# Will this change to a Trainium2 kernel pass its check?

The kernel runs 3 model parts in a row (jina, sd15, granite350) on the 8 cores of one Trainium2 chip. It is written with Tile and Bass and kept as a source tree under src/, which a build step joins into one file. The check builds it, runs it in the instruction-level simulator with the race detector on, and compares the outputs with a reference. The source before the change passes.

## The change

~~~diff
--- a/src/schedule.py
+++ b/src/schedule.py
@@ -75,9 +75,9 @@
     u = j_attend.units(k.jina.crit, 0) + j_attend.units(k.jina.rest, 3)
     steps = (j_attend.scores, j_attend.weigh, j_attend.invert, j_attend.turn, j_attend.mix)
     return [lambda i, *bank, f=f: f(k, u[i], *bank) for f in steps]
-def _keys(k, keys, n, bank, at=0):
-    for _ in range(n):
-        keys.send((bank, at))
+def _keys(k, n, *banks):
+    for i in range(n):
+        k.keys.send(banks[i % len(banks)])
 def _drip(drip, n):
     for _ in range(n):
         next(drip, None)
@@ -87,7 +87,7 @@
     s, x, r, b, c = _units(k)
     k.keys = g_keys.drip(k)
     next(k.keys)
-    turn = lambda n: lambda: _keys(k, k.keys, n, ps.P1, 512)
+    turn = lambda n: lambda: _keys(k, n, (ps.b4, 0), (ps.b5, 0))
     s(0, ps.P0), s(1, ps.P1), x(0, ps.P0), x(1, ps.P1), s(2, ps.P0), r(0), r(1), b(0), x(2, ps.P0)
     c(0), b(1), r(2), c(1), b(2), c(2)
     exchange.scatter(k, crit.mix_in[:], crit.mix[:])
@@ -100,7 +100,9 @@
     exchange.gather(k, k.sd15.cross[:], k.sd15.pack[:], "side")
     ffn.table(k, ffn.TANH)
     j_mixer.add_bias(k, crit)
-    r(3), b(3), s(4, ps.P0), x(4, ps.P0), c(3), turn(6)(), s(5, ps.P0), x(5, ps.P0)
+    r(3), b(3), s(4, ps.P0), x(4, ps.P0), c(3)
+    _keys(k, 6, (ps.P1, 512), (ps.b6, 0))
+    s(5, ps.P0), x(5, ps.P0)
     s_load.feed(k, crit.all)
     g_load.past_keys(k, 1, None)
     banks = (ps.P1[:, 0:512], 0), (ps.P1[:, 512:1024], 1), (ps.b6[:], 2)
@@ -115,7 +117,7 @@
     t, ps, rest, crit = k.sd15, k.ps, k.jina.rest, k.jina.crit
     every, sums = t.all[:, :, 0:160], t.sums[:, :, 0:160]
     s, x, r, b, c = _units(k)
-    turn = lambda n: lambda: _keys(k, k.keys, n, ps.P1, 512)
+    turn = lambda n: lambda: _keys(k, n, (ps.b4, 0), (ps.b5, 0))
     _norm(k, s_own.first_job(k, crit.y_t), turn(2), turn(1))
     exchange.gather(k, every, t.h[:].rearrange(FLAT))
     r(6), b(6), s(7, ps.P0), x(7, ps.P0), c(6), s(8, ps.P0), x(8, ps.P0), r(7), b(7), c(7)
@@ -138,7 +140,7 @@
     s_cross.add_bias(k, "sd15_b_co")
     s_cross.scores(k)
     ffn.table(k, ffn.TANH)
-    _keys(k, k.keys, 2, ps.P0)
+    _keys(k, 2, (ps.b4, 0), (ps.b5, 0))
     s_cross.values(k)
     ffn.table(k, ffn.LOGS)
     s_cross.project(k)
@@ -167,7 +169,7 @@
     drip(6)
     ffn.table(k, ffn.LOGS)
     norm.rms(k, g_project.job(k, "a"))
-    _keys(k, k.keys, 2, ps.P0)
+    _keys(k, 2, (ps.b4, 0), (ps.b5, 0))
     g_project.project(k)
     drip(6)
     ffn.table(k, ffn.TANH)
~~~

## Review

The change sends key drips, so far in ps.P1 column 512 and ps.P0, to ps.b4, ps.b5 and ps.b6; three of the six at line 103 stay in ps.P1. What does _keys in src/schedule.py send for each drip?

~~~text
$ cat -n src/schedule.py | sed -n '1,80p'
1	from src.common import consts, exchange, ffn, norm, rows_out, vectors
2	from src.common.ctx import Ctx
3	from src.common.warm import warm
4	from src.granite import attend as g_attend
5	from src.granite import config as granite
6	from src.granite import feed as g_feed
7	from src.granite import keys as g_keys
8	from src.granite import load as g_load
9	from src.granite import plan as g_plan
10	from src.granite import project as g_project
11	from src.jina import attend as j_attend
12	from src.jina import config as jina
13	from src.jina import load as j_load
14	from src.jina import mixer as j_mixer
15	from src.jina import plan as j_plan
16	from src.jina import qkv as j_qkv
17	from src.sd15 import config as sd15
18	from src.sd15 import cross as s_cross
19	from src.sd15 import feed as s_feed
20	from src.sd15 import load as s_load
21	from src.sd15 import memory as s_memory
22	from src.sd15 import own as s_own
23	from src.sd15 import plan as s_plan
24	FLAT = "p m r -> p (m r)"
25	def run(tc, ins, outs):
26	    k = Ctx(tc, ins, outs)
27	    k.const = consts.place(k.arena)
28	    k.jina = j_plan.place(k.arena)
29	    k.sd15 = s_plan.place(k.arena, k.jina)
30	    k.granite = g_plan.place(k.arena, k.jina)
31	    k.vec_rows = vectors.table(jina.VECTORS, sd15.VECTORS + granite.VECTORS)
32	    with tc.manual_schedule():
33	        _begin(k)
34	        _jina(k)
35	        _sd15(k)
36	        _granite(k)
37	def _norm(k, job, gap, rest):
38	    norm.center(k, job)
39	    gap()
40	    norm.finish(k, job)
41	    rest()
42	def _begin(k):
43	    name = lambda layer: [n for n, _ in layer]
44	    t, ps = k.jina, k.ps
45	    j_load.keys(k)
46	    consts.make(k)
47	    k.dve.memset(k.sd15.wcq[:, :, 640:688], 0.0)
48	    k.dve.memset(t.wo_c[64:128], 0.0)
49	    for p in (t.crit, t.rest):
50	        k.dve.memset(p.mix[:], 0.0)
51	    k.pid = k.sp.partition_id()
52	    k.parity = k.sp.snap(k.pid & 1)
53	    j_load.positions(k)
54	    consts.load_own(k)
55	    j_load.others(k)
56	    vectors.load(k, name(jina.VECTORS)[:3], "act")
57	    ffn.table(k, ffn.LOGS)
58	    warm(k, ps.b7, 10)
59	    vectors.load(k, name(jina.VECTORS)[3:], "sp")
60	    j_qkv.turn(k)
61	    j_qkv.keys(k)
62	    consts.spread_own(k, ps.b6)
63	    j_attend.gaps(k)
64	    vectors.make(k, 0, ps.b7)
65	    j_load.own(k)
66	    s_load.memory(k)
67	    s_load.own(k, None)
68	    vectors.load(k, name(sd15.VECTORS + granite.VECTORS), "sp")
69	    g_keys.shift_table(k)
70	    s_load.cross(k, None)
71	    j_qkv.project(k)
72	    j_attend.biases(k)
73	    g_load.past_keys(k, 0, None)
74	def _units(k):
75	    u = j_attend.units(k.jina.crit, 0) + j_attend.units(k.jina.rest, 3)
76	    steps = (j_attend.scores, j_attend.weigh, j_attend.invert, j_attend.turn, j_attend.mix)
77	    return [lambda i, *bank, f=f: f(k, u[i], *bank) for f in steps]
78	def _keys(k, keys, n, bank, at=0):
79	    for _ in range(n):
80	        keys.send((bank, at))
~~~

Lines 74 to 80 show that _keys sends one (bank, at) pair per key drip. The calls around each changed drip stand below line 80. Which banks do they pass, and in what order do they run?

~~~text
$ cat -n src/schedule.py | sed -n '78,157p'
78	def _keys(k, keys, n, bank, at=0):
79	    for _ in range(n):
80	        keys.send((bank, at))
81	def _drip(drip, n):
82	    for _ in range(n):
83	        next(drip, None)
84	def _jina(k):
85	    t, ps = k.jina, k.ps
86	    crit = t.crit
87	    s, x, r, b, c = _units(k)
88	    k.keys = g_keys.drip(k)
89	    next(k.keys)
90	    turn = lambda n: lambda: _keys(k, k.keys, n, ps.P1, 512)
91	    s(0, ps.P0), s(1, ps.P1), x(0, ps.P0), x(1, ps.P1), s(2, ps.P0), r(0), r(1), b(0), x(2, ps.P0)
92	    c(0), b(1), r(2), c(1), b(2), c(2)
93	    exchange.scatter(k, crit.mix_in[:], crit.mix[:])
94	    j_mixer.own_rows(k)
95	    s_memory.make(k)
96	    s(3, ps.P0), x(3, ps.P0)
97	    j_mixer.project(k, crit)
98	    _norm(k, j_mixer.job(k, crit, "a"), lambda: warm(k, ps.P1, 3, 512), lambda: warm(k, ps.P1, 2, 512))
99	    exchange.gather(k, crit.all[:], crit.x1_b[:].rearrange(FLAT))
100	    exchange.gather(k, k.sd15.cross[:], k.sd15.pack[:], "side")
101	    ffn.table(k, ffn.TANH)
102	    j_mixer.add_bias(k, crit)
103	    r(3), b(3), s(4, ps.P0), x(4, ps.P0), c(3), turn(6)(), s(5, ps.P0), x(5, ps.P0)
104	    s_load.feed(k, crit.all)
105	    g_load.past_keys(k, 1, None)
106	    banks = (ps.P1[:, 0:512], 0), (ps.P1[:, 512:1024], 1), (ps.b6[:], 2)
107	    ffn.whole(k, j_mixer.net(k, crit), (ps.P1, ps.b6), banks)
108	    ffn.table(k, ffn.LOGS)
109	    exchange.scatter(k, crit.sums[:], crit.all[:])
110	    r(4), r(5), b(4), s(6, ps.P0), x(6, ps.P0), c(4), b(5), c(5)
111	    vectors.make(k, 1, ps.b6)
112	    j_mixer.total(k, crit)
113	    _norm(k, j_mixer.job(k, crit, "m"), turn(2), turn(1))
114	def _sd15(k):
115	    t, ps, rest, crit = k.sd15, k.ps, k.jina.rest, k.jina.crit
116	    every, sums = t.all[:, :, 0:160], t.sums[:, :, 0:160]
117	    s, x, r, b, c = _units(k)
118	    turn = lambda n: lambda: _keys(k, k.keys, n, ps.P1, 512)
119	    _norm(k, s_own.first_job(k, crit.y_t), turn(2), turn(1))
120	    exchange.gather(k, every, t.h[:].rearrange(FLAT))
121	    r(6), b(6), s(7, ps.P0), x(7, ps.P0), c(6), s(8, ps.P0), x(8, ps.P0), r(7), b(7), c(7)
122	    s_own.residual(k, crit.y_t)
123	    s_own.scores(k)
124	    r(8), b(8), c(8)
125	    g_load.weights(k, "q", t.qk)
126	    s_own.values(k)
127	    exchange.scatter(k, sums, every)
128	    exchange.scatter(k, rest.mix_in[:], rest.mix[:], "side")
129	    rows_out.turn(k, crit.y_t, crit.y, 6, 32, ps.P0)
130	    j_mixer.project(k, rest)
131	    norm.center(k, j_mixer.job(k, rest, "a"))
132	    g_load.weights(k, "kvo", t.sums)
133	    s_cross.total(k)
134	    norm.center(k, s_cross.job(k, "c"))
135	    norm.finish(k, j_mixer.job(k, rest, "a"))
136	    norm.finish(k, s_cross.job(k, "c"))
137	    exchange.gather(k, rest.all[:], rest.x1_b[:].rearrange(FLAT), "side")
138	    s_cross.add_bias(k, "sd15_b_co")
139	    s_cross.scores(k)
140	    ffn.table(k, ffn.TANH)
141	    _keys(k, k.keys, 2, ps.P0)
142	    s_cross.values(k)
143	    ffn.table(k, ffn.LOGS)
144	    s_cross.project(k)
145	    g_keys.rotation(k)
146	    k.drip = ffn.drip(k, j_mixer.net(k, rest))
147	    drip = lambda n: lambda: _drip(k.drip, n)
148	    _norm(k, s_cross.job(k, "m"), drip(3), drip(3))
149	    exchange.gather(k, every, t.h[:].rearrange(FLAT))
150	    rows_out.send(k, "j_crit", crit.y, 32, 768, k.outs[0][0:256, :])
151	    ffn.table(k, ffn.TANH)
152	    s_cross.add_bias(k, "sd15_b_down")
153	    j_mixer.add_bias(k, rest)
154	    drip(7)()
155	    g_load.past_values(k, 0, 3, t.all)
156	    ffn.whole(k, s_feed.net(k), (ps.P1, ps.b6, ps.b7), ((ps.b7[:], 0), (ps.P1[:, 0:512], 0), (ps.P1[:, 512:1024], 1)))
157	    exchange.scatter(k, sums, every)
~~~

Lines 84 to 157 show drips after c(3), in _norm gaps at lines 113 and 119, and at line 141. The remainder of _granite is not shown yet. Which banks and steps surround the drip after g_project.job at line 170?

~~~text
$ cat -n src/schedule.py | sed -n '157,215p'
157	    exchange.scatter(k, sums, every)
158	    drip(12)()
159	    g_load.past_values(k, 3, 4, t.sums)
160	    g_load.weights(k, ("gate", "up", "down"), None)
161	    s_feed.total(k)
162	def _granite(k):
163	    t, ps, rest, crit = k.granite, k.ps, k.jina.rest, k.jina.crit
164	    every, sums = t.all[:, :, 0:128], t.sums[:, :, 0:128]
165	    drip = lambda n: _drip(k.drip, n)
166	    g_project.start(k, k.sd15.y_t)
167	    drip(6)
168	    ffn.table(k, ffn.LOGS)
169	    norm.rms(k, g_project.job(k, "a"))
170	    _keys(k, k.keys, 2, ps.P0)
171	    g_project.project(k)
172	    drip(6)
173	    ffn.table(k, ffn.TANH)
174	    g_attend.scores(k)
175	    drip(5)
176	    g_attend.weights(k)
177	    drip(3)
178	    g_attend.values(k)
179	    rows_out.turn(k, k.sd15.y_t, k.sd15.y, 5, 32, ps.P0)
180	    ffn.table(k, ffn.LOGS)
181	    drip(3)
182	    g_feed.out_project(k)
183	    norm.rms(k, g_project.job(k, "m"))
184	    exchange.gather(k, every, t.h[:].rearrange(FLAT))
185	    drip(60)
186	    exchange.scatter(k, rest.sums[:], rest.all[:], "side")
187	    rows_out.send(k, "s", k.sd15.y, 32, 640, k.outs[1][:, :])
188	    ffn.table(k, ffn.TANH)
189	    ffn.whole(k, g_feed.net(k), (ps.P1, ps.b6, ps.b7), ((ps.b6[:], 0), (ps.b7[:], 0)))
190	    exchange.scatter(k, sums, every)
191	    ffn.table(k, ffn.LOGS)
192	    warm(k, ps.P1, 5)
193	    g_feed.total(k)
194	    rows_out.turn(k, t.y_t, t.y, 8, 16, ps.P1)
195	    rows_out.send(k, "g", t.y, 16, 1024, k.outs[2][:, :], parity=False, stream=None)
196	    j_mixer.total(k, rest)
197	    norm.layer(k, j_mixer.job(k, rest, "m"))
198	    rows_out.turn(k, rest.y_t, rest.y, 6, 64, ps.P0)
199	    rows_out.send(k, "j_rest", rest.y, 64, 768, k.outs[0][256:768, :])
~~~

Lines 157 to 199 show the drip at line 170 between norm.rms and g_project.project. The drip body is not shown yet; line 88 of src/schedule.py names g_keys.drip. What does g_keys.drip do with the bank and column it receives?

~~~text
$ cat -n src/granite/keys.py | sed -n '1,80p'
1	import numpy as np
2	from concourse import mybir
3	from src.common import mm, vectors
4	from src.common.section import Section
5	ALU = mybir.AluOpType
6	def drip(k):
7	    t, eye = k.granite, k.const.eye
8	    bank, at = yield
9	    for i in range(16):
10	        past, keys, first = t.past[i // 4], t.keys[i // 4], 4 * (i % 4)
11	        with Section(k, "g_keys", past, keys, eye, bank) as s:
12	            for j in range(4):
13	                last = mm.turn(k, bank[:, at + 128 * j : at + 128 * j + 128], past[:, first + j, :], eye[:])
14	            n = s.pe(last)
15	            dst, src = keys[:, first : first + 4, :].rearrange("p i c -> p (i c)"), bank[:, at : at + 512]
16	            if i % 2:
17	                k.act.wait_ge(s.PE, n)
18	                s.act(k.act.copy(out=dst, in_=src))
19	            else:
20	                k.dve.wait_ge(s.PE, n)
21	                s.dve(k.dve.tensor_copy(out=dst, in_=src))
22	        bank, at = yield
23	def shift_table(k):
24	    shift = np.zeros((128, 128), np.float32)
25	    for e in range(128):
26	        shift[e, e + 32 if e % 64 < 32 else e - 32] = 1.0 if e % 64 < 32 else -1.0
27	    table = k.nc.inline_tensor(shift, name="shift_table")
28	    k.stream.load("g_load_shift", [(k.granite.shift, k.granite.shift[:], table[:, :])])
29	def rotation(k):
30	    t, c = k.granite, k.const
31	    cos, sin = (vectors.column(k, f"granite350_{x}") for x in ("cos", "sin"))
32	    with Section(k, "g_rotation", t.rot, t.shift, t.q2, c.eye, c.vec[1]) as s:
33	        d = s.dve(k.dve.tensor_scalar(out=t.shift[:], in0=t.shift[:], scalar1=sin, scalar2=None, op0=ALU.mult))
34	        k.dve.wait_ge(s.DVE, d)
35	        s.dve(k.dve.scalar_tensor_tensor(out=t.rot[:], in0=c.eye[:], scalar=cos, in1=t.shift[:], op0=ALU.mult, op1=ALU.add))
36	        s.dve(k.dve.memset(t.q2[:], 0.0))
~~~

Lines 8 to 22 run sixteen sections of four PE turns and one copy that alternates between ACT and DVE by job number, each section naming the whole bank. Hazards: live contents of b4, b5, b6 at lines 103, 113, 119, 141 and 170. The lines read so far did not show the yields of ffn.drip. At which points does ffn.drip yield with unread sums in b4 or b5?

~~~text
$ cat -n src/common/ffn.py | sed -n '79,130p'
79	def _leave(k, s, net, tiles, bank, at, on_act):
80	    src = bank[:, 0 : net.n * len(tiles)].rearrange("p (m r i) -> p m r i", m=len(tiles), r=8)
81	    dst = net.out[:, tiles[0] : tiles[-1] + 1]
82	    if at:
83	        (k.act if on_act else k.dve).wait_ge(s.PE, at)
84	    if on_act:
85	        return s.act(k.act.mul(dst, src, 0.5))
86	    return s.dve(k.dve.tensor_scalar(out=dst, in0=src, scalar1=0.5, scalar2=None, op0=ALU.mult))
87	def drip(k, net):
88	    ps = k.ps
89	    for m in range(len(net.widths)):
90	        for weights, bank in ((net.gate, ps.b4), (net.up, ps.b5)):
91	            lo, w = sum(net.widths[:m]), net.widths[m]
92	            for f in range(net.tiles):
93	                with Section(k, "ffn_drip", net.every, weights, bank) as s:
94	                    s.pe(k.pe.matmul(bank[0:w], lhsT=weights[:, f, lo : lo + w], rhs=net.x(f), start=f == 0, stop=f == net.tiles - 1, skip_group_check=True))
95	                yield
96	        _drip_gate(k, net, m)
97	        _drip_up(k, net, m)
98	    for m in range(net.tiles):
99	        bank = (ps.b4, ps.b5)[m % 2]
100	        for unit in range(len(net.widths)):
101	            with Section(k, "ffn_drip", net.hid[unit], net.down, bank) as s:
102	                s.pe(_sums(k, net, unit, (m,), bank[:]))
103	            yield
104	        with Section(k, "ffn_leave", net.every, bank) as s:
105	            _leave(k, s, net, (m,), bank[:], None, m % 2 == 0)
106	def _drip_gate(k, net, m):
107	    g, q, u = net.tmp[m % len(net.tmp)]
108	    with Section(k, "ffn_gate", g, q, u, vectors.tile_of(k, f"{net.name}_b_gate"), k.ps.b4) as s:
109	        _gate(k, s, net, m, k.ps.b4[:], None)
110	def _drip_up(k, net, m):
111	    with Section(k, "ffn_up", *net.tmp[m % len(net.tmp)], net.hid[m], vectors.tile_of(k, f"{net.name}_b_up"), k.ps.b5) as s:
112	        _up(k, s, net, m, k.ps.b5[:], None, None, None)
113	def total(k, parts, out):
114	    return mm.acc(k, out, ((k.const.eye[:], parts[:, r, :]) for r in range(8)))
~~~

Lines 87 to 105 of ffn.py keep gate sums in b4 and up sums in b5 across yields until both chains end; lines 146 to 170 draw that drip before the key drip. What do mm.turn and mm.acc write, with which start and stop flags?

~~~text
$ cat -n src/common/mm.py | sed -n '1,60p'
1	def acc(k, out, pairs):
2	    pairs = list(pairs)
3	    for i, (a, b) in enumerate(pairs):
4	        last = k.pe.matmul(out, lhsT=a, rhs=b, start=i == 0, stop=i == len(pairs) - 1)
5	    return last
6	def turn(k, out, src, eye):
7	    return k.pe.matmul(out, lhsT=src, rhs=eye, start=True, stop=True)
~~~

The position of ffn.drip at line 170 depends on net.tiles and net.widths of the rest net, built in src/jina/mixer.py. What values does net.widths have, and what do add_bias, project and job place in P1, P0, b5 and b6?

~~~text
$ cat -n src/jina/mixer.py | sed -n '1,70p'
1	from types import SimpleNamespace
2	from concourse import mybir
3	from src.common import ffn, mm, vectors
4	from src.common.section import Section
5	from src.jina.config import D, EPS, TILES
6	ACT, ALU = mybir.ActivationFunctionType, mybir.AluOpType
7	def banks(k, p):
8	    return (k.ps.P1, k.ps.b6) if p.part.first == 0 else (k.ps.P0, k.ps.b5)
9	def own_rows(k):
10	    t, bank, eye = k.jina, k.ps.P1, k.const.eye
11	    with Section(k, "j_own", t.xo, t.xo_t, bank, eye, k.const.vec[0]) as s:
12	        for m in range(TILES):
13	            last = mm.turn(k, bank[:, 128 * m : 128 * m + 96], t.xo[:, 128 * m : 128 * m + 128], eye[0:96, 0:96])
14	        n = s.pe(last)
15	        k.dve.wait_ge(s.PE, n)
16	        view = bank[:, 0:768].rearrange("p (m r) -> p m r", m=TILES)[:, :, 0:96]
17	        s.dve(k.dve.tensor_tensor(out=t.xo_t[:], in0=view, in1=vectors.columns(k, "jina_b_o", TILES, 96), op=ALU.add))
18	def _added(k, s, p, n, base):
19	    rows = p.part.rows
20	    view = banks(k, p)[0][:, 0 : TILES * rows].rearrange("p (m r) -> p m r", m=TILES)
21	    k.dve.wait_ge(s.PE, n)
22	    for out in (p.z_b, p.z):
23	        d = s.dve(k.dve.tensor_tensor(out=out[:], in0=view, in1=base, op=ALU.add))
24	        s.out(s.DVE, d, out)
25	def project(k, p):
26	    t, rows, half = k.jina, p.part.rows, p.part.half
27	    wide, _ = banks(k, p)
28	    first = 0 if p.part.first == 0 else 32
29	    with Section(k, "j_project", t.wo_ab, t.wo_c, t.xo_t, p.mix_in, wide) as s:
30	        for m in range(TILES):
31	            cols = slice(128 * m, 128 * m + 128)
32	            ab = ((t.wo_ab[:, g, cols], p.mix_in[:, 2 * g : 2 * g + 2, 0:half]) for g in range(4))
33	            c = ((t.wo_c[:, g, cols], p.mix_in[:, 2 * g : 2 * g + 2, half : 2 * half]) for g in range(4))
34	            last = mm.acc(k, wide[:, rows * m : rows * m + rows], (*ab, *c))
35	        _added(k, s, p, s.pe(last), t.xo_t[:, :, first : first + rows])
36	def job(k, p, x):
37	    outs = [(p.x1_b[:], p.x1_b), (p.x1[:], p.x1)] if x == "a" else [(p.y_t[:], p.y_t)]
38	    return SimpleNamespace(
39	        z=p.z[:], z_b=p.z_b[:], src=(p.z, p.z_b), bank=banks(k, p)[1], t=p, tiles=TILES, n=p.part.rows, dim=D,
40	        gain=f"jina_g_{x}", bias=f"jina_b_{x}", eps=EPS, outs=outs,
41	    )
42	def add_bias(k, p):
43	    with Section(k, "j_bias_down", p.x1, k.const.vec[0]) as s:
44	        s.dve(k.dve.tensor_tensor(out=p.x1[:], in0=p.x1[:], in1=vectors.columns(k, "jina_b_down", TILES, p.part.rows), op=ALU.add))
45	def total(k, p):
46	    wide, _ = banks(k, p)
47	    with Section(k, "j_total", p.sums, p.x1, wide, k.const.eye) as s:
48	        _added(k, s, p, s.pe(ffn.total(k, p.sums, wide[:, 0 : TILES * p.part.rows])), p.x1[:])
49	def net(k, p):
50	    t = k.jina
51	    x = p.all[:].rearrange("p r (m i) -> p m r i", m=TILES)
52	    return SimpleNamespace(
53	        name="jina", act="gelu", tiles=TILES, widths=(128, 128, 128), n=8 * p.part.rows, x=lambda f: x[:, f], every=p.all,
54	        gate=t.w_gate, up=t.w_up, down=t.w_down, tmp=p.big, hid=p.hid, out=x,
55	    )
~~~

mixer.py line 53 gives three widths of 128, and line 8 gives norm banks b6 for crit and b5 for rest; add_bias uses no bank. TILES is not shown yet. Which attend steps leave contents in b4, b5 or b6 for a later step around lines 103, 113 and 119?

~~~text
$ cat -n src/jina/attend.py | sed -n '24,100p'
24	    ]
25	def scores(k, u, bank):
26	    t = k.jina
27	    rows = slice(64, 128) if u.c == 1 else slice(0, 64)
28	    q, key = (t.q_c, t.k_c) if u.c == 2 else (t.q_ab, t.k_ab)
29	    with Section(k, "j_scores", q, key, bank) as s:
30	        for lo, hi in ((0, 512), (512, 768)):
31	            last = k.pe.matmul(bank[:, lo:hi], lhsT=q[rows, 128 * u.slot : 128 * u.slot + 128], rhs=key[rows, lo:hi], start=True, stop=True)
32	        s.pe(last)
33	def weigh(k, u, bank):
34	    t, b = k.jina, u.b
35	    both = lambda ap: ap.rearrange("p (a j) -> p a j", a=2)
36	    with Section(k, "j_weigh", t.bias[u.c], t.s[b], t.low[b]) as s:
37	        d = s.dve(k.dve.tensor_tensor_reduce(
38	            out=both(t.s[b][:]), in0=both(bank[:, 0:768]), in1=t.bias[u.c][:, :, window(u.slot)],
39	            scale=-1.0, scalar=3.0e38, op0=ALU.add, op1=ALU.min, accum_out=t.low[b][:],
40	        ))
41	        s.out(s.DVE, d, bank)
42	        k.act.wait_ge(s.DVE, d)
43	        a = s.act(k.act.activation(out=t.p[b][:], in_=t.s[b][:], func=ACT.Exp, bias=t.low[b][:], scale=-1.0, accum_out=t.sum[b][:]))
44	        s.out(s.ACT, a, t.p[b], t.sum[b])
45	def invert(k, u):
46	    t, b, diag = k.jina, u.b, k.jina.diag[u.d]
47	    with Section(k, "j_invert", t.sum[b], t.inv[b], diag, k.const.eye) as s:
48	        d = s.dve(k.dve.reciprocal(out=t.inv[b][:], in_=t.sum[b][:]))
49	        k.dve.wait_ge(s.DVE, d)
50	        s.dve(k.dve.tensor_scalar(out=diag[:], in0=k.const.eye[:], scalar1=t.inv[b][:], scalar2=None, op0=ALU.mult))
51	def turn(k, u):
52	    t, b, b4, b5, pt, diag = k.jina, u.b, k.ps.b4, k.ps.b5, k.jina.pt[u.d], k.jina.diag[u.d]
53	    with Section(k, "j_turn", pt) as s:
54	        at = lambda j: slice(128 * j, 128 * j + 128)
55	        for j in range(4):
56	            last = mm.turn(k, b4[:, at(j)], t.p[b][:, at(j)], diag[:])
57	        n = s.pe(last)
58	        k.act.wait_ge(s.PE, n)
59	        a = s.act(k.act.copy(out=pt[:, 0:512], in_=b4[:]))
60	        for j in range(2):
61	            last = mm.turn(k, b5[:, at(j)], t.p[b][:, at(4 + j)], diag[:])
62	        n = s.pe(last)
63	        s.out(s.PE, n, t.p[b], diag)
64	        k.dve.wait_ge(s.PE, n)
65	        d = s.dve(k.dve.tensor_copy(out=pt[:, 512:768], in_=b5[:, 0:256]))
66	        s.out(s.ACT, a, b4)
67	        s.out(s.DVE, d, b5)
68	def mix(k, u):
69	    t, p, pt, half = k.jina, u.p, k.jina.pt[u.d], u.p.part.half
70	    bank = k.ps.b5 if u.c == 2 else k.ps.b7
71	    rows = slice(64, 128) if u.c == 1 else slice(0, 64)
72	    out = bank[0:64, 384:512] if u.c == 2 else bank[rows, 0:128]
73	    with Section(k, "j_mix", t.v, bank, *([k.const.vec[0], p.mix] if u.c else [])) as s:
74	        n = s.pe(mm.acc(k, out, ((t.v[:, j, 64 * u.c : 64 * u.c + 64], pt[:, 128 * j : 128 * j + 128]) for j in range(6))))
75	        s.out(s.PE, n, pt)
76	        if u.c == 0:
77	            return
78	        blocks = 128 // half
79	        dst = p.mix[:, blocks * u.i : blocks * (u.i + 1), :]
80	        split = lambda ap: ap.rearrange("p (s i) -> p s i", i=half)
81	        if u.c == 1:
82	            k.act.wait_ge(s.PE, n)
83	            s.act(k.act.activation(out=dst[:, :, 0:half], in_=split(bank[:, 0:128]), func=ACT.Identity, bias=vectors.column(k, "jina_b_v", 0, 128)))
84	        else:
85	            k.dve.wait_ge(s.PE, n)
86	            bias = vectors.column(k, "jina_b_v", 1, 64)
87	            s.dve(k.dve.tensor_scalar(out=dst[0:64, :, half : 2 * half], in0=split(out), scalar1=bias, scalar2=None, op0=ALU.add))
~~~

attend.py lines 53 to 67 fill and read b4 and b5 inside one section in turn, and lines 73 to 87 do so with b5 for the c equal to 2 mix; the c equal to 0 mix leaves rows in b7, which the change does not touch. At line 141 the drip stands between s_cross.scores and s_cross.values. Which banks carry contents between these two?

~~~text
$ cat -n src/sd15/cross.py | sed -n '1,80p'
1	from types import SimpleNamespace
2	from concourse import mybir
3	from src.common import ffn, mm, softmax, vectors
4	from src.common.section import Section
5	from src.sd15.config import D, EPS, HEADS, MEM, ROWS, SCALE, TILES, WIDTH
6	ALU = mybir.AluOpType
7	FLAT = TILES * ROWS
8	def _added(k, s, y, n):
9	    t = k.sd15
10	    k.dve.wait_ge(s.PE, n)
11	    view = y.rearrange("p (m r) -> p m r", m=TILES)
12	    d = s.dve(k.dve.tensor_tensor(out=t.z_b[:], in0=view, in1=t.x[:], op=ALU.add))
13	    s.out(s.DVE, d, t.z_b)
14	    k.dve.wait_ge(s.DVE, d)
15	    s.dve(k.dve.tensor_tensor(out=t.x[:], in0=view, in1=t.x[:], op=ALU.add))
16	def job(k, x):
17	    t = k.sd15
18	    return SimpleNamespace(
19	        z=t.x[:], z_b=t.z_b[:], src=(t.x, t.z_b), bank=k.ps.b6, t=t, tiles=TILES, n=ROWS, dim=D, gain=f"sd15_g_{x}",
20	        bias=f"sd15_b_{x}", eps=EPS, outs=[(t.h[:], t.h)],
21	    )
22	def add_bias(k, name):
23	    t = k.sd15
24	    with Section(k, "s_bias", t.x, k.const.vec[1]) as s:
25	        s.dve(k.dve.tensor_tensor(out=t.x[:], in0=t.x[:], in1=vectors.columns(k, name, TILES, ROWS), op=ALU.add))
26	def total(k):
27	    t, bank = k.sd15, k.ps.P1
28	    with Section(k, "s_total_own", t.sums, t.x, k.const.eye, bank) as s:
29	        _added(k, s, bank[:, 0:FLAT], s.pe(ffn.total(k, t.sums[:, :, 0:FLAT], bank[:, 0:FLAT])))
30	def _head(ap, h):
31	    return ap[:, ROWS * h : ROWS * h + ROWS]
32	def scores(k):
33	    t, ps = k.sd15, k.ps
34	    one, two = ps.P1[:, 0:512], ps.P1[:, 512:1024]
35	    with Section(k, "s_cross", t.h, t.wcq, t.cross, t.cross_q, t.low, t.neg, t.sum, t.inv, k.const.eye, ps.P1) as s:
36	        for h in range(HEADS):
37	            last = mm.acc(k, _head(one, h), ((t.wcq[:, f, WIDTH * h : WIDTH * h + 128], t.h[:, f, :]) for f in range(TILES)))
38	        n = s.pe(last)
39	        k.act.wait_ge(s.PE, n)
40	        a = s.act(k.act.copy(out=t.cross_q[:], in_=one[0:WIDTH, 0 : HEADS * ROWS]))
41	        k.pe.wait_ge(s.ACT, a)
42	        for h in range(HEADS):
43	            g, j = divmod(h, 4)
44	            last = k.pe.matmul(two[32 * j : 32 * j + 32, MEM * g : MEM * g + MEM], lhsT=_head(t.cross_q, h), rhs=t.cross[0:WIDTH, h, 0:MEM], start=True, stop=True, tile_position=(0, 32 * j))
45	        n = s.pe(last)
46	        a, d = softmax.rows(k, s, two[:, 0 : 2 * MEM].rearrange("p (g n) -> p g n", g=2), t.p[:, :, 0:MEM], t, 2, SCALE, n)
47	        s.out(s.ACT, a, t.p)
48	        s.out(s.DVE, d, *t.diag)
49	def values(k):
50	    t, ps = k.sd15, k.ps
51	    mix = ps.P1[0:WIDTH, 0 : HEADS * ROWS]
52	    with Section(k, "s_cross_values", t.cross, t.cross_mix, t.p, t.pt, *t.diag, ps.P1, ps.b6) as s:
53	        for g in range(2):
54	            last = mm.turn(k, ps.b6[:, 128 * g : 128 * g + 128], t.p[:, g, 0:MEM], t.diag[g][:])
55	        n = s.pe(last)
56	        k.act.wait_ge(s.PE, n)
57	        a = s.act(k.act.copy(out=t.pt[:, 0], in_=ps.b6[:, 0:256]))
58	        k.pe.wait_ge(s.ACT, a)
59	        for h in range(HEADS):
60	            last = k.pe.matmul(_head(mix, h), lhsT=t.cross[:, h, MEM : MEM + WIDTH], rhs=t.pt[:, 0, 32 * h : 32 * h + 32], start=True, stop=True)
61	        n = s.pe(last)
62	        k.act.wait_ge(s.PE, n)
63	        s.act(k.act.copy(out=t.cross_mix[:], in_=mix))
64	def project(k):
65	    t, bank = k.sd15, k.ps.P1
66	    with Section(k, "s_project", t.wco, t.cross_mix, t.x, bank) as s:
67	        for m in range(TILES):
68	            last = mm.acc(k, bank[:, ROWS * m : ROWS * m + ROWS], ((t.wco[:, h, 128 * m : 128 * m + 128], t.cross_mix[:, ROWS * h : ROWS * h + ROWS]) for h in range(HEADS)))
69	        _added(k, s, bank[:, 0:FLAT], s.pe(last))
~~~

cross.py lines 32 to 63 use P1 and b6 and none of b4 or b5 between scores and values. For line 170 the count of draws on the rest net matters. The draws on k.drip before line 170 stand at lines 148, 154, 158 and 167: 3+3+7+12+6 = 31. What does src/jina/config.py give for TILES?

~~~text
$ cat -n src/jina/config.py | sed -n '1,40p'
1	HEADS4, ALL = ("core_a", "core_b"), ("core_a", "core_b", "hbm")
2	D, TILES, HIDDEN, HEAD = 768, 6, 384, 64
3	EPS = 1e-05
4	SHARDS = {
5	    **{f"jina_w_{x}": (None, HEADS4) for x in "qkv"},
6	    **{f"jina_b_{x}": (HEADS4,) for x in "qkv"},
7	    "jina_slope": (HEADS4,),
8	    **{f"jina_w_{x}": (None, ALL) for x in ("gate", "up")},
9	    **{f"jina_b_{x}": (ALL,) for x in ("gate", "up")},
10	    "jina_w_down": (ALL, None),
11	}
12	VECTORS = [
13	    *((f"jina_b_{x}", (128, 64)) for x in "qkv"),
14	    *((f"jina_{x}", (128,) * 6) for x in ("b_o", "g_a", "b_a", "b_down", "g_m", "b_m")),
15	    *((f"jina_b_{x}", (128,) * 3) for x in ("gate", "up")),
16	]
17	class Part:
18	    def __init__(self, name, first, count, slots):
19	        self.name, self.first, self.count, self.slots = name, first, count, slots
20	        self.rows, self.half = count // 8, count // 16
21	CRIT = Part("crit", 0, 256, (0,))
22	REST = Part("rest", 256, 512, (1, 2))
~~~

TILES is 6, so 31 = 2*12+6+1: at line 170 b4 holds the unread third gate sum and b5 the first of six up terms. A group check might refuse it. Do the docs say what refuses a matmul or a read in an unfinished accumulation group?

~~~text
$ grep -rnE 'group_check|accumulation group|[Ss]tart=True|start=False|open group|zero region' docs
(library or docs, not printed)
~~~

The grep pointed to memories/02-psum.md, whose lines 166 to 173 treat the cases in which the simulator raises. Does a matmul with skip_group_check=True open a group that a later checked turn would meet in b5?

~~~text
$ cat -n docs/trainium-docs/memories/02-psum.md | sed -n '154,174p'
(library or docs, not printed)
~~~

Line 169 of 02-psum.md says a skipping matmul opens no group, so ffn_drip in b5 makes no checked turn raise. The drip at line 170 lands on the ffn.drip banks with gate sum m=2 unread. Does the check report wrong values rather than an error?

## Verdict

1. Of sixteen key jobs (6+3+3+2+2 sends) in P0 and P1, the change moves thirteen to b4, b5 or, at line 103, b6; the other three at line 103 stay in P1.
2. Lines 103, 113, 119: attend.py 53-87 consumes b4 and b5 inside j_turn and j_mix; mixer.py 42-44 uses no bank. Closed for these steps.
3. Line 141: cross.py 32-63 uses P1 and b6, and k.drip is created only at line 146. Closed.
4. Line 170 fires. ffn.py 90-97 keeps gate sums in b4 and up sums in b5 across yields until both chains end. Draws before line 170: 3+3+7+12+6 = 31. With TILES 6 and three widths, 31 = 2*12+6+1: the gate sum of m=2 stands unread in b4, and the first up term stands in b5. The old P0 left both alone.
5. keys.py 12-15 now overwrites all 512 columns of both. _drip_gate reads keys as gate values, and the up chain continues with start=False over key data.
6. 02-psum.md 169-173: skip_group_check matmuls open no group, the tensor is the same and the data stay finite, so no error is likely. The third hidden unit, and so the j_rest output, comes out wrong.

Forecast: wrong values.

## The check

~~~text
tile_stack_jina_sd15_granite350.py: 35 modules, 1491 lines
Relative error of output 0 in the simulator: 4.049e-01
Relative error of output 1 in the simulator: 7.099e-03
Relative error of output 2 in the simulator: 7.398e-03
E   AssertionError: relative error 4.049176e-01 > 2e-2 in output 0
E   assert 0.4049175778332012 < 0.02
1 failed
~~~

## Finding the cause

The check reported wrong values: output 0 at a relative error of 4.049e-01 against 2e-2, outputs 1 and 2 within it. Granite files name no P0, and ffn.whole closes its b7 sums before line 170. Does the check pass with that drip on P0 and b7?

The assertion names output 0, which line 199 fills with j_rest rows 256 to 768. The rest net is computed by ffn.drip, whose lines 90 to 97 hold gate sums in b4 and up sums in b5 over several yields. By the key drip after norm.rms of g_project.job it has been drawn 3+3+7+12+6 = 31 times, which is 2*12+6+1. The third gate sum thus waits unread in b4, and b5 holds the first of six up terms. The last hunk of the change sends two key jobs to b4 and b5 there; their start=True turns overwrite both sums. _drip_gate then reads key data and the up chain goes on over it. The matmuls of ffn.drip skip the group check, so the comparison alone reports it.

~~~diff
--- a/src/schedule.py
+++ b/src/schedule.py
@@ -169,7 +169,7 @@
     drip(6)
     ffn.table(k, ffn.LOGS)
     norm.rms(k, g_project.job(k, "a"))
-    _keys(k, 2, (ps.b4, 0), (ps.b5, 0))
+    _keys(k, 2, (ps.P0, 0), (ps.b7, 0))
     g_project.project(k)
     drip(6)
     ffn.table(k, ffn.TANH)
~~~

The check will likely pass: the two last key jobs still alternate between two tensors, b4 and b5 keep the sums of ffn.drip, and output 0 should return below 2e-2, while outputs 1 and 2 likely stay near 7e-3.

~~~text
tile_stack_jina_sd15_granite350.py: 35 modules, 1491 lines
Relative error of output 0 in the simulator: 3.980e-03
Relative error of output 1 in the simulator: 7.099e-03
Relative error of output 2 in the simulator: 7.398e-03
1 passed
~~~

## Why

ffn.drip (src/common/ffn.py) keeps a gate sum in b4 and an up sum in b5 across yields. Before the key jobs behind norm.rms in _granite (src/schedule.py) it has been drawn 3+3+7+12+6 = 31 times, 2*12+6+1: b4 holds the third gate sum, unread, and b5 the first of six up terms. The change sent those two jobs there, whose start=True turns overwrite all 512 columns, and output 0 missed the reference by 4.049e-01. With P0 and b7 instead, nothing else altered, its error fell to 3.980e-03 and the check passed. The runs do not separate the damage in b4 from that in b5.

Key jobs in b4 and b5 failed while ffn.drip's sums stood there unread or unfinished; at that point P0 alone, and P0 with b7, held, as did b4 and b5 before ffn.drip began.

Read before the verdict: src/schedule.py:1-80, src/schedule.py:78-157, src/schedule.py:157-215, src/granite/keys.py:1-80, src/common/ffn.py:79-130, src/common/mm.py:1-60, src/jina/mixer.py:1-70, src/jina/attend.py:24-100, src/sd15/cross.py:1-80, src/jina/config.py:1-40, docs/trainium-docs/memories/02-psum.md:154-174.
